# Will this change to a Trainium2 kernel pass its check?

The kernel runs 3 model parts in a row (tinyllama, hgrn, minicpm2) on the 8 cores of one Trainium2 chip. It is written with Tile and Bass and kept as a source tree under src/, which a build step joins into one file. The check builds it, runs it in the instruction-level simulator with the race detector on, and compares the outputs with a reference. The source before the change passes.

## The change

~~~diff
--- a/src/common/exchange.py
+++ b/src/common/exchange.py
@@ -6,6 +6,7 @@
 FROM_ALL = "recv3"
 DRAM = "dram"
 SLOTS = 64
+LOOSE = 6
 ROWS = "R p f -> S p R f"
 class Exchange:
     def __init__(self, cx, groups):
@@ -19,7 +20,7 @@
         self.todo = [name for name, _ in group]
         self._settle()
         landing = [self._landing(*tile) for _, tiles in group for tile in tiles]
-        slots = SLOTS if self.at == 0 else 2 * len(landing)
+        slots = SLOTS if self.at == 0 else 2 * len(group)
         self.opening = cx.tc.collective(replica_groups=GROUPS, shared_outs=landing, sems=slots, stream=f"group{self.at % 2}")
         self.cc = self.opening.__enter__()
         self.free = list(self.cc.sems)
@@ -37,7 +38,7 @@
         if not self.todo:
             self.opening.__exit__(None, None, None)
             self._open_next()
-    def _settle(self, loose=2):
+    def _settle(self, loose=LOOSE):
         for key in list(self.unread)[: max(len(self.unread) - loose, 0)]:
             cc, slot, count, sources = self.unread.pop(key)
             cc.wait_inc(slot, count, acquire_for_writing=sources, block_collective=True)
@@ -50,7 +51,7 @@
         cx.tc.add_manual_dep(gate.ins, instruction.ins.name, how, reason="one exchange after the other")
     def send(self, name, parts, form="repeat"):
         assert self.todo[0] == name, (self.todo, name)
-        self._settle(3)
+        self._settle()
         cc, arrived, read = self.cc, self.free.pop(), self.free.pop()
         total = 0
         for dst, src, pattern in parts:
--- a/src/hgrn/mlp.py
+++ b/src/hgrn/mlp.py
@@ -13,7 +13,7 @@
         for j in range(2):
             for side in range(2):
                 at = side * 512 + (i + j) * 128
-                last = matmul.accumulate(cx, [(ps[:, j, side], lambda k, at=at: cx.stream.ktile("wgu2", k, "wgu2_rest")[:, at : at + 128])], ktiles)
+                last = matmul.accumulate(cx, [(ps[:, j, side], lambda k, at=at: cx.stream.ktile("wgu2", k)[:, at : at + 128])], ktiles)
         waiting.append((i, ps))
         if i >= 2 * early:
             for j, ps in waiting:
@@ -45,7 +45,7 @@
         if tile in (1, 7):
             next(scale)
         at = side * 512 + i * 128
-        last = matmul.accumulate(cx, [(ps[:, side, i], lambda k: cx.stream.ktile("wgu2", k, "wgu2_rest")[:, at : at + 128])], ktiles)
+        last = matmul.accumulate(cx, [(ps[:, side, i], lambda k: cx.stream.ktile("wgu2", k)[:, at : at + 128])], ktiles)
     by = cx["row4" + part.name][:].unsqueeze(1).to_broadcast([128, 8, n])
     pre, side = cx.tile("pre", [128, 2, 4, n], F32), cx.tile("side", [128, 4, n], BF16)
     nc.vector.tensor_tensor(out=pre[:].rearrange("p s i t -> p (s i) t"), in0=ps[:].rearrange("p s i t -> p (s i) t"), in1=by, op=ALU.mult)
--- a/src/hgrn/plan.py
+++ b/src/hgrn/plan.py
@@ -8,14 +8,14 @@
     ("keep", 512, "gatesA", "proj2", 4), ("leave", 512, "gatesA", "gatesB", 2), ("feed", 512, "gatesA", "proj2", 4),
     ("lift2", 512, "gatesA", "gatesB", 2), ("side2", 256, "gatesA", "proj2", 4), ("trail", 512, "gatesA", "proj2", 4),
     ("z", 256, "gatesA", "mix", 6), ("z_fullA", 2048, "upA", "proj2"), ("z_halfA", 2304, "upA", "proj2"),
-    ("z_fullB", 2048, "gatesA", "proj2"), ("z_halfB", 2304, "gatesA", "proj2"), ("z_fullT", 384, "gatesA", "tail"), ("z_halfT", 448, "gatesA", "tail"),
-    ("z_fullD", 1664, "gatesA", "mix"), ("z_halfD", 1888, "gatesA", "mix"),
-    ("xn2", 1024, "proj2", "up3", 4), ("xg2", 512, "proj2", "mix", 4), ("xg2_allA", 4096, "gatesA", "tail"), ("xg2_allB", 4096, "gatesA", "scores"),
-    ("xg2_allT", 768, "gatesA", "tail"), ("xg2_allD", 3328, "gatesA", "proj3"),
+    ("z_fullB", 2048, "upA", "proj2"), ("z_halfB", 2304, "upA", "proj2"), ("z_fullT", 384, "upA", "tail"), ("z_halfT", 448, "upA", "tail"),
+    ("z_fullD", 1664, "upA", "mix"), ("z_halfD", 1888, "upA", "mix"),
+    ("xn2", 1024, "proj2", "up3", 4), ("xg2", 512, "proj2", "mix", 4), ("xg2_allA", 4096, "upA", "tail"), ("xg2_allB", 4096, "upA", "scores"),
+    ("xg2_allT", 768, "upA", "tail"), ("xg2_allD", 3328, "qkv3", "proj3"),
     ("row4", 512, "proj2", "proj3", 4), ("hid2", 1024, "proj2", "up3", 4),
     ("part2", 4096, "tail", "up3", 2), ("part2T", 768, "tail", "up3"),
-    ("recv2A", 4096, "gatesA", "up3"), ("recv2T", 768, "gatesA", "qkv3"), ("recv2B", 4096, "qkv3", "up3"), ("recv2D", 3328, "qkv3", "up3"),
-    ("y1", 1536, "proj2", "fin3"), ("landing", 4096, "qkv3", "fin3"), ("x3", 100, "proj2", "up3"), ("x3_all", 832, "gatesA", "qkv3"),
+    ("recv2A", 4096, "upA", "up3"), ("recv2T", 768, "upA", "qkv3"), ("recv2B", 4096, "qkv3", "up3"), ("recv2D", 3328, "qkv3", "up3"),
+    ("y1", 1536, "proj2", "fin3"), ("landing", 4096, "qkv3", "fin3"), ("x3", 100, "proj2", "up3"), ("x3_all", 832, "upA", "qkv3"),
 ]
 def rows_192(name):
     def fill(ins, t):
@@ -28,9 +28,8 @@
 LOADS = [
     Load("wg2", "proj", "gatesB", by_ktiles(KT, 640, 2, lambda ins: [(0, ins["hgrn_w_f"]), (256, ins["hgrn_w_u"]), (448, ins["hgrn_w_y"])])),
     Load("wp2", "proj", "mix", rows_192("hgrn_w_o_own")),
-    Load("wgu2", "upA", "proj3", _gate_up[:3]),
-    Load("wgu2_rest", "downB", "proj3", _gate_up[3:]),
-    Load("wd2", "downB", "up3", by_ktiles(4, 1536, 1, lambda ins: [(0, ins["hgrn_w_mdown"])])),
+    Load("wgu2", "downB", "proj3", _gate_up),
+    Load("wd2", "gatesB", "up3", by_ktiles(4, 1536, 1, lambda ins: [(0, ins["hgrn_w_mdown"])])),
 ]
 def join_ends(cx):
     for t in cx.stream.arrived["wg2"]:
--- a/src/minicpm2/plan.py
+++ b/src/minicpm2/plan.py
@@ -27,11 +27,11 @@
     return [(t[:], ins["minicpm2_w_down"].rearrange("(k p) n -> p k n", p=120))]
 LOADS = [
     Load("k_past", "upA", "proj2", _past("minicpm2_k_past")),
-    Load("wq3", "downB", "qkv3", by_ktiles(KT, 320, 4, lambda ins: [(at, ins["minicpm2_w_" + x]) for at, x in ((0, "q"), (192, "k"), (256, "v"))])),
-    Load("v_past", "gatesB", "mix", _past("minicpm2_v_past")),
-    Load("wp3", "gatesB", "proj3", rows_192("minicpm2_w_o_own")),
-    Load("wgu3", "tail", "up3", by_ktiles(KT, 960, 1, lambda ins: [(0, ins["minicpm2_w_gate"]), (480, ins["minicpm2_w_up"])])),
-    Load("wd3", "mix", "up3", [([120, 4, 1536], _down)]),
+    Load("wq3", "gatesB", "qkv3", by_ktiles(KT, 320, 4, lambda ins: [(at, ins["minicpm2_w_" + x]) for at, x in ((0, "q"), (192, "k"), (256, "v"))])),
+    Load("v_past", "tail", "mix", _past("minicpm2_v_past")),
+    Load("wp3", "tail", "proj3", rows_192("minicpm2_w_o_own")),
+    Load("wgu3", "qkv3", "up3", by_ktiles(KT, 960, 1, lambda ins: [(0, ins["minicpm2_w_gate"]), (480, ins["minicpm2_w_up"])])),
+    Load("wd3", "up3", "up3", [([120, 4, 1536], _down)]),
 ]
 EXCHANGES = {
     "m": [("m_full", "", [128, 8, SEQS], BF16), ("m_half", "", [128, 9, SEQS], BF16)],
--- a/src/schedule.py
+++ b/src/schedule.py
@@ -12,12 +12,14 @@
 BUFFERS = consts.BUFFERS + p1.BUFFERS + p2.BUFFERS + p3.BUFFERS + [b for load in LOADS for b in load.buffers()]
 EXCHANGES = p1.EXCHANGES | p2.EXCHANGES | p3.EXCHANGES
 GROUPS = (
-    ("mixA", "mixB", "mixC", "xg1A", "xg1 sums A", "xg1B", "xg1 sums B", "xg1C", "xg1 sums C"),
-    ("part1A", "y0gA", "y0g sums A", "part1B", "part1C", "y0gB", "zA", "y0g sums B", "y0gC", "y0g sums C"),
-    ("zB", "xg2A", "zT", "xg2 sums A", "xg2B", "xg2T", "xg2 sums T", "xg2 sums B", "zD", "part2T", "part2A", "x3", "y0", "xg2D", "xg2 sums D"),
-    ("part2B", "m", "x4", "part2D", "y1AB", "y2", "y1C"),
+    ("mixA", "mixB", "xg1A", "xg1 sums A", "mixC", "xg1B", "xg1 sums B", "xg1C", "xg1 sums C"),
+    (
+        "part1A", "y0gA", "y0g sums A", "part1B", "part1C", "y0gB", "y0g sums B", "zA", "y0gC", "y0g sums C", "zB", "zT",
+        "xg2A", "xg2 sums A", "xg2T", "xg2 sums T", "xg2B", "xg2 sums B", "zD", "part2T", "part2A", "x3",
+    ),
+    ("y0", "xg2D", "xg2 sums D", "part2B", "m", "x4", "part2D", "y1AB", "y2", "y1C"),
 )
-UP, DOWN, GATES = (6, 0, 1, 2), (3, 4, 5), (6, 0, 1, 2, 4)
+UP, DOWN = (6, 0, 1, 2), (3, 4, 5)
 ORDERED = {getattr(mybir.EngineType, e) for e in ("PE", "Activation", "DVE", "Pool", "SP")}
 def run(tc, ins, outs):
     places = arena.solve(BUFFERS)
@@ -47,22 +49,21 @@
     consts.build(cx)
     qkv1.prepare(cx)
     matmul.keep_warm(cx, 7168, 4)
-    attention.run(cx)
+    woven = attention.run(cx)
+    some(woven, 1)
     vectors.turn(cx)
     gates.prepare(cx)
     a, b, c = (project1.run(cx, chunk, n) for n, chunk in enumerate(ALL))
     cx.stream.hold(some(a, 1))
     cx.stream.feed("wgu1", count=2)
-    some(a, 2)
-    some(b, 2)
-    some(a, 1)
-    some(b, 1)
+    go(a, woven)
+    some(b, 3)
     some(c, 2)
     some(b, 1)
     some(c, 1)
     up, scale = mlp1.up_by_rows(cx, A, (3, 4, 5)), mlp1.row(cx, A)
     cx.stream.hold(some(up, 1))
-    cx.stream.feed("wgu1", "wd1", "wg2", "wp2", "wgu2", "k_past")
+    cx.stream.feed("wgu1", "wd1", "wg2", "wp2", "k_past")
     go(c)
     some(up, 6)
     some(scale, 1)
@@ -81,40 +82,42 @@
     up, summed = mlp1.up(cx, C, UP), finish1.reduce(cx, A, 3)
     some(up, 2)
     some(summed, 1)
-    go(up, summed)
+    cx.stream.hold(some(up, 1))
+    go(summed)
 def hgrn(cx):
-    cx.stream.feed("wgu2_rest", "wd2", "wq3")
+    cx.stream.feed("wgu2")
     p2.join_ends(cx)
     go(mlp1.down(cx, B, DOWN), mlp1.down(cx, C, DOWN))
-    go(gates.run(cx, A, GATES))
-    turning, summed = cache.turn(cx, (3, 5)), finish1.reduce(cx, B, 5)
+    gated, summed, turning = gates.run(cx, A, (6, 0, 1, 2, 4)), finish1.reduce(cx, B, 5), cache.turn(cx, (3, 5))
+    some(gated, 2)
     some(summed, 1)
-    go(scan.run(cx, A, [A]), summed)
-    some(turning, 5)
-    go(finish1.reduce(cx, C, 3))
-    some(turning, 5)
-    cx.stream.feed("v_past", "wp3")
-    go(gates.run(cx, B, GATES))
-    gated = gates.run(cx, C, (3, 5, 6, 0, 1))
+    go(gated, summed)
+    some(turning, 2)
+    go(scan.run(cx, A, [A]), finish1.reduce(cx, C, 3))
+    some(turning, 8)
+    gated = gates.run(cx, B, (6, 0, 1, 2, 4))
+    cx.stream.hold(some(gated, 1))
+    cx.stream.feed("wd2", "wq3")
+    go(gated)
+    a, b = project2.run(cx, A, A, 3), project2.run(cx, B, B, 4)
+    gated = gates.run(cx, C, (5, 6, 0, 1, 2))
+    some(a, 1)
     some(gated, 1)
     go(scan.run(cx, B, [B]), gated)
-    a, b = project2.run(cx, A, A, 2), project2.run(cx, B, B, 4)
-    some(a, 2)
     sent = scan.run(cx, C, [TAIL, BODY])
     some(sent, 1)
     go(a)
     qkv3.prepare(cx)
     go(turning)
-    some(b, 2)
-    t = project2.run(cx, TAIL, C, 6)
-    some(t, 2)
-    go(t, b)
+    some(b, 1)
+    go(project2.run(cx, TAIL, C, 6), b, sent)
     scale, up = mlp2.row(cx, A), mlp2.up(cx, A, (0, 1), early=1)
     some(scale, 1)
     some(up, 1)
-    go(scale, up, sent)
-    cx.stream.feed("wgu3")
+    go(scale, up)
     few, down = mlp2.few(cx, TAIL, (2, 3)), mlp2.down(cx, A, (4, 5, 6))
+    cx.stream.hold(some(few, 1))
+    cx.stream.feed("v_past", "wp3")
     go(few, down, finish2.reduce(cx, TAIL, TAIL, 2))
     d, scale, up = project2.run(cx, BODY, C, 6), mlp2.row(cx, B), mlp2.up(cx, B, (0, 1), early=1)
     some(scale, 1)
@@ -125,10 +128,10 @@
     return d, stored
 def minicpm2(cx, d, stored):
     asking, scored = qkv3.run(cx), scores.run(cx)
-    some(asking, 1)
+    cx.stream.hold(some(asking, 1))
+    cx.stream.feed("wgu3")
     go(d)
     go(stored, asking, scored)
-    cx.stream.feed("wd3")
     go(mlp2.down(cx, B, (4, 5, 6)), mix.run(cx))
     scale, up = mlp2.row(cx, BODY), mlp2.up(cx, BODY, (4, 5), early=1)
     some(scale, 1)
@@ -138,7 +141,10 @@
     stored = finish2.store(cx, (A, B), 3)
     some(stored, 1)
     matmul.keep_warm(cx, 1024, 3)
-    go(mlp3.up(cx), stored, mlp3.down(cx))
+    raised = mlp3.up(cx)
+    cx.stream.hold(some(raised, 1))
+    cx.stream.feed("wd3")
+    go(raised, stored, mlp3.down(cx))
     last = finish3.run(cx)
     some(last, 1)
     go(finish2.reduce(cx, BODY, BODY, 3))
--- a/src/tinyllama/attention.py
+++ b/src/tinyllama/attention.py
@@ -71,11 +71,14 @@
     b.send(cx.nc.vector.tensor_copy)
     c.peak(1)
     c.exponents(1)
+    c.normalise(0)
+    c.normalise(1)
+    yield
     for pair, copy in enumerate((cx.nc.vector.tensor_copy, cx.nc.scalar.copy)):
-        c.normalise(pair)
         c.flip(pair, copy)
         c.mix(pair)
     c.send(cx.nc.scalar.copy)
+    yield
 class Tile:
     def __init__(self, cx, t):
         self.cx, self.t, self.keys = cx, t, (t + 1) * 128
--- a/src/tinyllama/plan.py
+++ b/src/tinyllama/plan.py
@@ -7,11 +7,11 @@
     ("gain32", 64, "in", "attn"), ("wide", 1536, "in", "attn"), ("table", 1536, "in", "attn"), ("wkv", 4096, "in", "attn"),
     ("raw", 768, "in", "attn", 2), ("both", 1536, "in", "attn", 2), ("turned", 2304, "in", "attn"), ("v", 1152, "in", "attn"),
     ("p", 1536, "in", "attn", 4), ("pT", 1536, "in", "attn", 4),
-    ("mixT", 512, "in", "upA", 3), ("mix_all", 4096, "in", "proj", 3),
-    ("xn1", 1024, "proj", "gatesA", 3), ("xg1", 512, "proj", "downB", 3),
+    ("mixT", 512, "in", "upB", 3), ("mix_all", 4096, "in", "proj", 3),
+    ("xn1", 1024, "proj", "gatesA", 3), ("xg1", 512, "proj", "gatesA", 3),
     ("xg1_allA", 4096, "in", "upA"), ("xg1_allB", 4096, "in", "upB"), ("xg1_allC", 4096, "in", "upC"),
     ("row2", 512, "upA", "upC", 3), ("hid1A", 1536, "upA", "downA"), ("hid1B", 1536, "upB", "downB"), ("hid1C", 1536, "upC", "downB"),
-    ("part1", 4096, "downA", "gatesB", 2), ("recv1A", 4096, "upA", "upC"), ("recv1B", 4096, "upA", "gatesA"), ("recv1C", 4096, "upA", "gatesA"),
+    ("part1", 4096, "downA", "gatesB", 3), ("recv1A", 4096, "upA", "upC"), ("recv1B", 4096, "upA", "gatesA"), ("recv1C", 4096, "upA", "gatesA"),
     ("y0", 512, "upC", "qkv3", 3), ("y0g", 512, "upC", "tail", 3),
     ("y0g_allA", 4096, "upA", "gatesA"), ("y0g_allB", 4096, "upA", "gatesB"), ("y0g_allC", 4096, "upA", "gatesB"),
 ]
~~~

## Review

The change alters src/common/exchange.py, the plans, src/hgrn/mlp.py, src/schedule.py and src/tinyllama/attention.py. exchange.py holds the altered settling and slot count. How does it open groups, hand out semaphores, order the sends and settle the unread slots?

~~~text
$ cat -n src/common/exchange.py | sed -n '1,79p'
1	from concourse import mybir
2	from concourse.replica_groups import get_cc_xor_peer_info
3	from src.common.ctx import F32
4	GROUPS = [list(range(8))]
5	ARMS = 256
6	FROM_ALL = "recv3"
7	DRAM = "dram"
8	SLOTS = 64
9	ROWS = "R p f -> S p R f"
10	class Exchange:
11	    def __init__(self, cx, groups):
12	        self.cx, self.groups, self.at, self.todo, self.unread = cx, groups, -1, [], {}
13	        self._open_next()
14	    def _open_next(self):
15	        self.at += 1
16	        if self.at == len(self.groups):
17	            return
18	        cx, group = self.cx, self.groups[self.at]
19	        self.todo = [name for name, _ in group]
20	        self._settle()
21	        landing = [self._landing(*tile) for _, tiles in group for tile in tiles]
22	        slots = SLOTS if self.at == 0 else 2 * len(landing)
23	        self.opening = cx.tc.collective(replica_groups=GROUPS, shared_outs=landing, sems=slots, stream=f"group{self.at % 2}")
24	        self.cc = self.opening.__enter__()
25	        self.free = list(self.cc.sems)
26	    def _landing(self, buffer, chunk, shape, dtype):
27	        cx = self.cx
28	        if buffer != DRAM:
29	            tile = cx.tile(buffer, shape, dtype, chunk)
30	            if buffer == FROM_ALL:
31	                cx.nc.gpsimd.memset(tile[:], 0.0)
32	            return tile[:]
33	        cx.live[DRAM + chunk] = cx.nc.dram_tensor(f"landing_{chunk}", list(shape), dtype)
34	        return cx[DRAM + chunk][:, :, :]
35	    def _sent(self, name):
36	        assert self.todo.pop(0) == name, name
37	        if not self.todo:
38	            self.opening.__exit__(None, None, None)
39	            self._open_next()
40	    def _settle(self, loose=2):
41	        for key in list(self.unread)[: max(len(self.unread) - loose, 0)]:
42	            cc, slot, count, sources = self.unread.pop(key)
43	            cc.wait_inc(slot, count, acquire_for_writing=sources, block_collective=True)
44	    def finish(self):
45	        self._settle(0)
46	    def hold(self, instruction):
47	        cx = self.cx
48	        gate = cx.nc.gpsimd.memset(cx.tile("tiny", [1, 1], F32)[:], 0.0)
49	        how = mybir.DependencyInfo(mybir.DependencyClass.Sync, mybir.DependencyReason.DATA)
50	        cx.tc.add_manual_dep(gate.ins, instruction.ins.name, how, reason="one exchange after the other")
51	    def send(self, name, parts, form="repeat"):
52	        assert self.todo[0] == name, (self.todo, name)
53	        self._settle(3)
54	        cc, arrived, read = self.cc, self.free.pop(), self.free.pop()
55	        total = 0
56	        for dst, src, pattern in parts:
57	            total += cc.remote_dma_broadcast_einops(dst, src, remote_sem=arrived, local_sem=read, **{form: pattern})
58	        cc.wait_inc(arrived, total, acquire=[dst for dst, _, _ in parts])
59	        count = len(parts) * self.cx.nc.gpsimd.remote_dma_broadcast_local_sem_inc
60	        self.unread[name] = (cc, read, count, [src for _, src, _ in parts])
61	        self._sent(name)
62	    def send_192(self, name, full, half, sent_full, sent_half):
63	        self.send(name, [(full, sent_full, ROWS), (half[0:64, 1:9], sent_half, ROWS), (half[64:128, 0:8], sent_half, ROWS)])
64	    def send_words(self, name, dst, src):
65	        self.send(name, [(dst[:].bitcast(F32), src[:].bitcast(F32), ROWS)])
66	    def send_to_rank0(self, name, dst, slot, src):
67	        assert self.todo[0] == name, (self.todo, name)
68	        cx, cc, arrived = self.cx, self.cc, self.free.pop()
69	        for arm in cx.tc.SwitchCoreId([mybir.EngineType.Pool], n=ARMS):
70	            rank = arm.logical % 8
71	            peer = _route(arm, rank, 0)
72	            for to, what in zip(slot(rank), src):
73	                cc.remote_dma(to, what, remote_sem=arrived, pid=peer.peer_pid, routing_id=peer.peer_routing_id, dma_engine_mask=peer.peer_dma_mask)
74	            if rank == 0:
75	                engines = len(src) * sum(bin(_route(arm, r, 0).peer_dma_mask).count("1") for r in range(8))
76	                cc.wait_inc(arrived, engines, acquire=[dst])
77	        self._sent(name)
78	def _route(arm, sender, receiver):
79	    return get_cc_xor_peer_info(arm.logical - arm.logical % 8 + sender, sender ^ receiver, node_id_4=arm.node_id_4)
~~~

exchange.py line 54 pops two semaphores for each send, lines 40 to 43 settle the oldest unread sends beyond loose, and line 43 waits on the group object stored with the send. What order of work do lines 1 to 80 of src/schedule.py set around GROUPS, run and the tinyllama function?

~~~text
$ cat -n src/schedule.py | sed -n '1,80p'
1	from concourse import bass, mybir
2	from src.common import arena, consts, matmul, vectors
3	from src.common.chunks import A, ALL, B, BODY, C, TAIL
4	from src.common.ctx import BF16, F32, Ctx
5	from src.common.exchange import Exchange
6	from src.common.stream import Stream
7	from src.common.weave import run as go, some
8	from src.tinyllama import plan as p1, inputs, qkv as qkv1, attention, project as project1, mlp as mlp1, finish as finish1
9	from src.hgrn import plan as p2, gates, scan, project as project2, mlp as mlp2, finish as finish2
10	from src.minicpm2 import plan as p3, cache, qkv as qkv3, scores, mix, project as project3, mlp as mlp3, finish as finish3
11	LOADS = vectors.LOADS + p1.LOADS + p2.LOADS + p3.LOADS
12	BUFFERS = consts.BUFFERS + p1.BUFFERS + p2.BUFFERS + p3.BUFFERS + [b for load in LOADS for b in load.buffers()]
13	EXCHANGES = p1.EXCHANGES | p2.EXCHANGES | p3.EXCHANGES
14	GROUPS = (
15	    ("mixA", "mixB", "mixC", "xg1A", "xg1 sums A", "xg1B", "xg1 sums B", "xg1C", "xg1 sums C"),
16	    ("part1A", "y0gA", "y0g sums A", "part1B", "part1C", "y0gB", "zA", "y0g sums B", "y0gC", "y0g sums C"),
17	    ("zB", "xg2A", "zT", "xg2 sums A", "xg2B", "xg2T", "xg2 sums T", "xg2 sums B", "zD", "part2T", "part2A", "x3", "y0", "xg2D", "xg2 sums D"),
18	    ("part2B", "m", "x4", "part2D", "y1AB", "y2", "y1C"),
19	)
20	UP, DOWN, GATES = (6, 0, 1, 2), (3, 4, 5), (6, 0, 1, 2, 4)
21	ORDERED = {getattr(mybir.EngineType, e) for e in ("PE", "Activation", "DVE", "Pool", "SP")}
22	def run(tc, ins, outs):
23	    places = arena.solve(BUFFERS)
24	    with tc.tile_pool(name="arena", bufs=1) as sbuf, tc.psum_pool(name="banks", bufs=1) as psum:
25	        cx = Ctx(tc, dict(ins), outs, sbuf, psum, places)
26	        owned = bass.ds((cx.pid % 6) * 256, 256)
27	        for name in ("hgrn_w_o", "minicpm2_w_o"):
28	            cx.ins[name + "_own"] = cx.ins[name][:, owned]
29	        for name in vectors.OWNED:
30	            cx.ins[name + "_own"] = cx.ins[name][owned]
31	        cx.ins["tinyllama_x_own"] = cx.ins["tinyllama_x"][:, bass.ds(cx.pid * 256, 256)]
32	        cx.stream = Stream(cx, LOADS)
33	        with tc.manual_schedule(engines=ORDERED):
34	            start(cx)
35	            tinyllama(cx)
36	            minicpm2(cx, *hgrn(cx))
37	            cx.exchange.finish()
38	def start(cx):
39	    consts.warm(cx)
40	    consts.identity(cx, "ident", BF16)
41	    consts.identity(cx, "ident32", F32)
42	    inputs.load(cx)
43	    cx.stream.feed("vec_rows", "wo1", "x_own", "own_rows", "bias_o")
44	    cx.stream.feed("wgu1", count=8)
45	    cx.exchange = Exchange(cx, [[(name, EXCHANGES[name]) for name in group] for group in GROUPS])
46	def tinyllama(cx):
47	    consts.build(cx)
48	    qkv1.prepare(cx)
49	    matmul.keep_warm(cx, 7168, 4)
50	    attention.run(cx)
51	    vectors.turn(cx)
52	    gates.prepare(cx)
53	    a, b, c = (project1.run(cx, chunk, n) for n, chunk in enumerate(ALL))
54	    cx.stream.hold(some(a, 1))
55	    cx.stream.feed("wgu1", count=2)
56	    some(a, 2)
57	    some(b, 2)
58	    some(a, 1)
59	    some(b, 1)
60	    some(c, 2)
61	    some(b, 1)
62	    some(c, 1)
63	    up, scale = mlp1.up_by_rows(cx, A, (3, 4, 5)), mlp1.row(cx, A)
64	    cx.stream.hold(some(up, 1))
65	    cx.stream.feed("wgu1", "wd1", "wg2", "wp2", "wgu2", "k_past")
66	    go(c)
67	    some(up, 6)
68	    some(scale, 1)
69	    some(up, 2)
70	    go(scale)
71	    scale = mlp1.row(cx, B)
72	    some(up, 2)
73	    some(scale, 1)
74	    some(up, 3)
75	    go(scale, up)
76	    up, scale = mlp1.up(cx, B, UP), mlp1.row(cx, C)
77	    some(up, 1)
78	    some(scale, 1)
79	    some(up, 1)
80	    go(scale, up, mlp1.down(cx, A, DOWN))
~~~

What do lines 81 to 147 of src/schedule.py order for the hgrn and minicpm2 layers before the change?

~~~text
$ cat -n src/schedule.py | sed -n '81,147p'
81	    up, summed = mlp1.up(cx, C, UP), finish1.reduce(cx, A, 3)
82	    some(up, 2)
83	    some(summed, 1)
84	    go(up, summed)
85	def hgrn(cx):
86	    cx.stream.feed("wgu2_rest", "wd2", "wq3")
87	    p2.join_ends(cx)
88	    go(mlp1.down(cx, B, DOWN), mlp1.down(cx, C, DOWN))
89	    go(gates.run(cx, A, GATES))
90	    turning, summed = cache.turn(cx, (3, 5)), finish1.reduce(cx, B, 5)
91	    some(summed, 1)
92	    go(scan.run(cx, A, [A]), summed)
93	    some(turning, 5)
94	    go(finish1.reduce(cx, C, 3))
95	    some(turning, 5)
96	    cx.stream.feed("v_past", "wp3")
97	    go(gates.run(cx, B, GATES))
98	    gated = gates.run(cx, C, (3, 5, 6, 0, 1))
99	    some(gated, 1)
100	    go(scan.run(cx, B, [B]), gated)
101	    a, b = project2.run(cx, A, A, 2), project2.run(cx, B, B, 4)
102	    some(a, 2)
103	    sent = scan.run(cx, C, [TAIL, BODY])
104	    some(sent, 1)
105	    go(a)
106	    qkv3.prepare(cx)
107	    go(turning)
108	    some(b, 2)
109	    t = project2.run(cx, TAIL, C, 6)
110	    some(t, 2)
111	    go(t, b)
112	    scale, up = mlp2.row(cx, A), mlp2.up(cx, A, (0, 1), early=1)
113	    some(scale, 1)
114	    some(up, 1)
115	    go(scale, up, sent)
116	    cx.stream.feed("wgu3")
117	    few, down = mlp2.few(cx, TAIL, (2, 3)), mlp2.down(cx, A, (4, 5, 6))
118	    go(few, down, finish2.reduce(cx, TAIL, TAIL, 2))
119	    d, scale, up = project2.run(cx, BODY, C, 6), mlp2.row(cx, B), mlp2.up(cx, B, (0, 1), early=1)
120	    some(scale, 1)
121	    some(up, 1)
122	    go(scale, up)
123	    stored = finish1.store(cx, 5)
124	    some(stored, 1)
125	    return d, stored
126	def minicpm2(cx, d, stored):
127	    asking, scored = qkv3.run(cx), scores.run(cx)
128	    some(asking, 1)
129	    go(d)
130	    go(stored, asking, scored)
131	    cx.stream.feed("wd3")
132	    go(mlp2.down(cx, B, (4, 5, 6)), mix.run(cx))
133	    scale, up = mlp2.row(cx, BODY), mlp2.up(cx, BODY, (4, 5), early=1)
134	    some(scale, 1)
135	    some(up, 1)
136	    go(scale, up, project3.run(cx))
137	    go(mlp2.down(cx, BODY, (4, 5, 6)), finish2.reduce(cx, A, A, 1), finish2.reduce(cx, B, B, 2))
138	    stored = finish2.store(cx, (A, B), 3)
139	    some(stored, 1)
140	    matmul.keep_warm(cx, 1024, 3)
141	    go(mlp3.up(cx), stored, mlp3.down(cx))
142	    last = finish3.run(cx)
143	    some(last, 1)
144	    go(finish2.reduce(cx, BODY, BODY, 3))
145	    stored = finish2.store(cx, (C,), 2)
146	    some(stored, 1)
147	    go(last, stored)
~~~

src/schedule.py line 21 names the five engines whose instruction order line 33's manual_schedule fixes. How does src/common/ctx.py create or reuse a named tile?

~~~text
$ cat -n src/common/ctx.py | sed -n '1,28p'
1	from concourse import mybir
2	BF16, F32, I32 = mybir.dt.bfloat16, mybir.dt.float32, mybir.dt.int32
3	ALU, ACT = mybir.AluOpType, mybir.ActivationFunctionType
4	BANK = 2048
5	class Ctx:
6	    def __init__(self, tc, ins, outs, sbuf, psum, places):
7	        self.tc, self.nc, self.ins, self.outs = tc, tc.nc, ins, outs
8	        self.sbuf, self.psum, self.places = sbuf, psum, places
9	        self.live, self.turns = {}, {}
10	        self.pid = self.nc.sync.partition_id()
11	    def tile(self, name, shape, dtype, chunk=""):
12	        place = name + chunk if name + chunk in self.places else name
13	        offset, step, slots = self.places[place]
14	        turn = self.turns.get(place, 0)
15	        self.turns[place] = turn + 1
16	        size = 2 if dtype == BF16 else 4
17	        for n in shape[1:]:
18	            size *= n
19	        assert size <= step, f"{name}: {size} bytes in a buffer of {step}"
20	        t = self.sbuf.tile(list(shape), dtype, offset=offset + (turn % slots) * step, name=f"{name}{turn}")
21	        self.live[name + chunk] = t
22	        return t
23	    def __getitem__(self, name):
24	        return self.live[name]
25	    def bank(self, shape, dtype, ring):
26	        turn = self.turns.get(ring, 0)
27	        self.turns[ring] = turn + 1
28	        return self.psum.tile(list(shape), dtype, offset=ring[turn % len(ring)] * BANK, name=f"bank{ring[turn % len(ring)]}")
~~~

Which buffers, loads and exchange landings does src/hgrn/plan.py declare before the change, with their sizes and stages?

~~~text
$ cat -n src/hgrn/plan.py | sed -n '1,48p'
1	from src.common.chunks import A, B, BODY, TAIL
2	from src.common.ctx import BF16, F32
3	from src.common.stream import Load, by_ktiles
4	from src.hgrn.config import KT
5	BUFFERS = [
6	    ("half_bias", 8, "in", "gatesB"), ("ones_row", 256, "in", "mix"),
7	    ("row3", 512, "gatesA", "gatesB", 2), ("gate_pre", 512, "gatesA", "gatesB", 2), ("gate_tanh", 512, "gatesA", "gatesB", 2),
8	    ("keep", 512, "gatesA", "proj2", 4), ("leave", 512, "gatesA", "gatesB", 2), ("feed", 512, "gatesA", "proj2", 4),
9	    ("lift2", 512, "gatesA", "gatesB", 2), ("side2", 256, "gatesA", "proj2", 4), ("trail", 512, "gatesA", "proj2", 4),
10	    ("z", 256, "gatesA", "mix", 6), ("z_fullA", 2048, "upA", "proj2"), ("z_halfA", 2304, "upA", "proj2"),
11	    ("z_fullB", 2048, "gatesA", "proj2"), ("z_halfB", 2304, "gatesA", "proj2"), ("z_fullT", 384, "gatesA", "tail"), ("z_halfT", 448, "gatesA", "tail"),
12	    ("z_fullD", 1664, "gatesA", "mix"), ("z_halfD", 1888, "gatesA", "mix"),
13	    ("xn2", 1024, "proj2", "up3", 4), ("xg2", 512, "proj2", "mix", 4), ("xg2_allA", 4096, "gatesA", "tail"), ("xg2_allB", 4096, "gatesA", "scores"),
14	    ("xg2_allT", 768, "gatesA", "tail"), ("xg2_allD", 3328, "gatesA", "proj3"),
15	    ("row4", 512, "proj2", "proj3", 4), ("hid2", 1024, "proj2", "up3", 4),
16	    ("part2", 4096, "tail", "up3", 2), ("part2T", 768, "tail", "up3"),
17	    ("recv2A", 4096, "gatesA", "up3"), ("recv2T", 768, "gatesA", "qkv3"), ("recv2B", 4096, "qkv3", "up3"), ("recv2D", 3328, "qkv3", "up3"),
18	    ("y1", 1536, "proj2", "fin3"), ("landing", 4096, "qkv3", "fin3"), ("x3", 100, "proj2", "up3"), ("x3_all", 832, "gatesA", "qkv3"),
19	]
20	def rows_192(name):
21	    def fill(ins, t):
22	        src = ins[name]
23	        whole = src.rearrange("(c r) n -> r c n", r=192)
24	        pairs = src.rearrange("(j h r) n -> h r j n", h=2, r=192)
25	        return [(t[:, 0:8], whole[0:128]), (t[0:64, 8:12], pairs[0, 128:192]), (t[64:128, 8:12], pairs[1, 128:192])]
26	    return [([128, KT, 256], fill)]
27	_gate_up = by_ktiles(KT, 1024, 1, lambda ins: [(0, ins["hgrn_w_mgate"]), (512, ins["hgrn_w_mup"])])
28	LOADS = [
29	    Load("wg2", "proj", "gatesB", by_ktiles(KT, 640, 2, lambda ins: [(0, ins["hgrn_w_f"]), (256, ins["hgrn_w_u"]), (448, ins["hgrn_w_y"])])),
30	    Load("wp2", "proj", "mix", rows_192("hgrn_w_o_own")),
31	    Load("wgu2", "upA", "proj3", _gate_up[:3]),
32	    Load("wgu2_rest", "downB", "proj3", _gate_up[3:]),
33	    Load("wd2", "downB", "up3", by_ktiles(4, 1536, 1, lambda ins: [(0, ins["hgrn_w_mdown"])])),
34	]
35	def join_ends(cx):
36	    for t in cx.stream.arrived["wg2"]:
37	        cx.nc.scalar.copy(t[:, :, 192:256], t[:, :, 384:448])
38	def _part(c):
39	    return {
40	        "z": [("z_full", c.name, [128, 8, c.n], BF16), ("z_half", c.name, [128, 9, c.n], BF16)],
41	        "xg2": [("xg2_all", c.name, [128, 8, 2 * c.n], BF16)],
42	        "xg2 sums ": [("sums_all", "xg2" + c.name, [8, c.n], F32)],
43	        "part2": [("recv2", c.name, [128, 8, 2 * c.n], BF16)],
44	    }
45	EXCHANGES = {name + c.name: tiles for c in (A, B, TAIL, BODY) for name, tiles in _part(c).items()}
46	EXCHANGES["y1AB"] = [("dram", "y1AB", [8, 128, 512], BF16)]
47	EXCHANGES["y1C"] = [("landing", "y1C", [128, 8, 256], BF16)]
48	EXCHANGES["x3"] = [("x3_all", "", [128, 8, 50], BF16)]
~~~

With the sizes known, a hazard so far: a source tile overwritten before its later settling, with part2 having two slots in src/hgrn/plan.py line 16. Where are exchange sends called in src/?

~~~text
$ grep -rnE 'exchange\.|stream\.hold|stream\.feed' src
src/minicpm2/mix.py:39:    cx.exchange.send_192("m", cx["m_full"], cx["m_half"], mA[:], mB[:])
src/minicpm2/project.py:20:    cx.exchange.send_words("x4", cx["x4_all"], x4)
src/minicpm2/finish.py:7:    cx.exchange.send_to_rank0("y2", recv[:], lambda r: [recv[rows, r] for rows in groups], [cx["part3"][rows] for rows in groups])
src/schedule.py:37:            cx.exchange.finish()
src/schedule.py:43:    cx.stream.feed("vec_rows", "wo1", "x_own", "own_rows", "bias_o")
src/schedule.py:44:    cx.stream.feed("wgu1", count=8)
src/schedule.py:54:    cx.stream.hold(some(a, 1))
src/schedule.py:55:    cx.stream.feed("wgu1", count=2)
src/schedule.py:64:    cx.stream.hold(some(up, 1))
src/schedule.py:65:    cx.stream.feed("wgu1", "wd1", "wg2", "wp2", "wgu2", "k_past")
src/schedule.py:86:    cx.stream.feed("wgu2_rest", "wd2", "wq3")
src/schedule.py:96:    cx.stream.feed("v_past", "wp3")
src/schedule.py:116:    cx.stream.feed("wgu3")
src/schedule.py:131:    cx.stream.feed("wd3")
src/common/residual.py:19:    cx.exchange.send(name + chunk.name, [(every[:], sent[:].rearrange("p m t -> p (m t)"), ROWS)])
src/common/residual.py:27:    cx.exchange.send(f"{name} sums {chunk.name}", [(cx["sums_all" + name + chunk.name][:], sums[:], "R p f -> S (R p) f")])
src/common/residual.py:39:        cx.exchange.send_to_rank0(name, every[:, :, :], lambda r: [every[r]], [sent])
src/common/residual.py:44:        cx.exchange.send_to_rank0(name, every[:], lambda r: [every[:, r]], [sent])
src/tinyllama/inputs.py:5:    cx.stream.feed("x1", count=1)
src/tinyllama/inputs.py:6:    cx.stream.feed("gain1")
src/tinyllama/inputs.py:7:    cx.stream.feed("x1", count=1)
src/tinyllama/inputs.py:8:    cx.stream.feed("angles", "raw_kv", "x1", "wq")
src/tinyllama/mlp.py:55:    cx.exchange.send("part1" + chunk.name, [(recv[:], part[:].rearrange("p s m t -> p s (m t)"), "R p S f -> S p R f")], form="rearrange")
src/tinyllama/attention.py:119:        cx.exchange.send("mix" + chunk.name, [(cx["mix_all" + chunk.name][:], mixT[:].rearrange("p m t -> p (m t)"), ROWS)])
src/hgrn/mlp.py:37:    cx.exchange.send("part2" + part.name, [(recv[:], out[:].rearrange("p s m t -> p s (m t)"), "R p S f -> S p R f")], form="rearrange")
src/hgrn/finish.py:18:    cx.exchange.send_words("x3", cx["x3_all"], x3)
src/hgrn/scan.py:18:        cx.exchange.send_192("z" + name, cx["z_full" + name], cx["z_half" + name], *(z[:, tokens] for z in sent))
~~~

src/hgrn/mlp.py is where the change edits the wgu2 reads. In which order does mlp.py allocate, write and send part2, and on which engines?

~~~text
$ cat -n src/hgrn/mlp.py | sed -n '1,64p'
1	from src.common import glu, matmul, norm, pipeline
2	from src.common.ctx import ACT, ALU, BF16, F32
3	from src.hgrn.config import D, KT, OWNERS
4	def row(cx, whole):
5	    return norm.gathered_row(cx, cx["sums_allxg2" + whole.name][:OWNERS], D, "row4", (7,), whole.name)
6	def up(cx, part, ring, early=0):
7	    x, n = cx["xg2_all" + part.name], part.n
8	    hid = cx.tile("hid2", [128, 4, n], BF16, part.name)
9	    ktiles = [(k, x[:, k // 2, (k % 2) * n : (k % 2) * n + n]) for k in range(KT)]
10	    waiting = []
11	    for i in (0, 2):
12	        ps = cx.bank([128, 2, 2, n], F32, ring)
13	        for j in range(2):
14	            for side in range(2):
15	                at = side * 512 + (i + j) * 128
16	                last = matmul.accumulate(cx, [(ps[:, j, side], lambda k, at=at: cx.stream.ktile("wgu2", k, "wgu2_rest")[:, at : at + 128])], ktiles)
17	        waiting.append((i, ps))
18	        if i >= 2 * early:
19	            for j, ps in waiting:
20	                glu.gated(cx, ps[:], cx["row4" + part.name][:], hid[:, j : j + 2, :])
21	            waiting = []
22	        yield last
23	def down(cx, part, ring):
24	    hid, n = cx["hid2" + part.name], part.n
25	    out = cx.tile("part2", [128, 8, 2, n], BF16, part.name)
26	    cx.nc.gpsimd.memset(out[:, OWNERS:], 0.0)
27	    def weights(s, m, k):
28	        at = s * 256 + m * 128
29	        return cx.stream.ktile("wd2", k)[:, at : at + 128]
30	    used = [hid, *cx.stream.arrived["wd2"]]
31	    pipeline.sums(cx, "down2", [128, 2, n], ring, OWNERS, [(k, hid[:, k, :]) for k in range(4)], weights, used, (out, lambda s: out[:, s]))
32	    yield
33	    _send(cx, part, out)
34	    yield
35	def _send(cx, part, out):
36	    recv = cx["recv2" + part.name]
37	    cx.exchange.send("part2" + part.name, [(recv[:], out[:].rearrange("p s m t -> p s (m t)"), "R p S f -> S p R f")], form="rearrange")
38	def few(cx, part, banks):
39	    nc, x, n, scale = cx.nc, cx["xg2_all" + part.name], part.n, row(cx, part)
40	    hid = cx.tile("hid2", [128, 4, n], BF16, part.name)
41	    ktiles = [(k, x[:, k // 2, (k % 2) * n : (k % 2) * n + n]) for k in range(KT)]
42	    ps = cx.bank([128, 2, 4, n], F32, (banks[0],))
43	    for tile in range(8):
44	        side, i = tile // 4, tile % 4
45	        if tile in (1, 7):
46	            next(scale)
47	        at = side * 512 + i * 128
48	        last = matmul.accumulate(cx, [(ps[:, side, i], lambda k: cx.stream.ktile("wgu2", k, "wgu2_rest")[:, at : at + 128])], ktiles)
49	    by = cx["row4" + part.name][:].unsqueeze(1).to_broadcast([128, 8, n])
50	    pre, side = cx.tile("pre", [128, 2, 4, n], F32), cx.tile("side", [128, 4, n], BF16)
51	    nc.vector.tensor_tensor(out=pre[:].rearrange("p s i t -> p (s i) t"), in0=ps[:].rearrange("p s i t -> p (s i) t"), in1=by, op=ALU.mult)
52	    nc.scalar.activation(out=side[:], in_=pre[:, 0], func=ACT.Silu)
53	    nc.vector.tensor_tensor(out=hid[:], in0=side[:], in1=pre[:, 1], op=ALU.mult)
54	    yield last
55	    out = cx.tile("part2", [128, 8, 2, n], BF16, part.name)
56	    nc.gpsimd.memset(out[:, OWNERS:], 0.0)
57	    ps = cx.bank([128, OWNERS, 2, n], F32, (banks[1],))
58	    for s in range(OWNERS):
59	        for m in range(2):
60	            at = s * 256 + m * 128
61	            matmul.accumulate(cx, [(ps[:, s, m], lambda k: cx.stream.ktile("wd2", k)[:, at : at + 128])], [(k, hid[:, k, :]) for k in range(4)])
62	    nc.vector.tensor_copy(out[:, :OWNERS], ps[:])
63	    _send(cx, part, out)
64	    yield
~~~

part2A and part2D share slot 0, and mlp.py line 26 clears the part of part2D from OWNERS on, on Pool, before line 37's send, which first settles. In src/common/residual.py, lines 19 and 27 call send, which adds to the unread list, and lines 39 and 44 call send_to_rank0, which adds nothing to it. Which sends are settled ones, and which tiles are their sources?

~~~text
$ cat -n src/common/residual.py | sed -n '1,52p'
1	from concourse import mybir
2	from src.common import vectors
3	from src.common.ctx import ACT, ALU, BF16, F32
4	from src.common.exchange import DRAM, ROWS
5	def reduce_received(cx, received, residual, out, ring):
6	    nc, n = cx.nc, received.shape[2]
7	    ps = cx.bank([128, n], F32, ring)
8	    for r in range(8):
9	        nc.tensor.matmul(ps[:], lhsT=cx["ident"][:], rhs=received[:, r, :], start=r == 0, stop=r == 7)
10	    nc.vector.tensor_tensor(out=out, in0=ps[:].rearrange("p (m t) -> p m t", m=2), in1=residual, op=ALU.add)
11	def with_gain(cx, chunk, x, gain, name):
12	    n = chunk.n
13	    sent = cx.tile(name, [128, 2, n], BF16)
14	    g = vectors.columns(cx, gain, 2).unsqueeze(2).to_broadcast([128, 2, n])
15	    cx.nc.vector.tensor_tensor(out=sent[:], in0=x, in1=g, op=ALU.mult)
16	    return sent
17	def gather(cx, chunk, sent, name):
18	    every = cx[name + "_all" + chunk.name]
19	    cx.exchange.send(name + chunk.name, [(every[:], sent[:].rearrange("p m t -> p (m t)"), ROWS)])
20	def send_sums(cx, chunk, name):
21	    nc, n, sq = cx.nc, chunk.n, cx["sq" + name + chunk.name]
22	    ps = cx.bank([1, n], F32, (7,))
23	    for m in range(2):
24	        nc.tensor.matmul(ps[:], lhsT=cx["ones"][:], rhs=sq[:, m, :], start=m == 0, stop=m == 1)
25	    sums = cx.tile("sums", [1, n], F32)
26	    nc.vector.tensor_copy(sums[:], ps[:])
27	    cx.exchange.send(f"{name} sums {chunk.name}", [(cx["sums_all" + name + chunk.name][:], sums[:], "R p f -> S (R p) f")])
28	def store(cx, name, cols, out, owners, ring):
29	    nc, groups = cx.nc, len(cols)
30	    own = cx.tile("y_own", [128, groups, 256], BF16)
31	    for g, part in enumerate(cols):
32	        ps = cx.bank([128, 256], BF16, ring)
33	        for m in range(2):
34	            nc.tensor.transpose(ps[:, m * 128 : m * 128 + 128], part[:, m], cx["ident"][:])
35	        nc.scalar.copy(own[:, g, :], ps[:])
36	    sent = own[:].rearrange("p g c -> p (g c)")
37	    if DRAM + name in cx.live:
38	        every = cx[DRAM + name]
39	        cx.exchange.send_to_rank0(name, every[:, :, :], lambda r: [every[r]], [sent])
40	        out = out.rearrange("(g p) (r c) -> g r p c", p=128, r=owners)
41	        src = [every[:owners, :, g * 256 : g * 256 + 256] for g in range(groups)]
42	    else:
43	        every = cx["landing" + name]
44	        cx.exchange.send_to_rank0(name, every[:], lambda r: [every[:, r]], [sent])
45	        out = out.rearrange("(g p) (r c) -> g p r c", p=128, r=owners)
46	        src = [every[:, :owners, g * 256 : g * 256 + 256] for g in range(groups)]
47	    yield
48	    for arm in cx.tc.SwitchCoreId([mybir.EngineType.SP], n=128):
49	        if arm.logical % 8 == 0:
50	            for g in range(groups):
51	                nc.sync.dma_start(out=out[g], in_=src[g])
52	    yield
~~~

residual.py shows send_to_rank0 for stores, so y0 never enters unread. Which docs lines say when a tile with an explicit offset is released and what follows if it is used later?

~~~text
$ grep -rnE '(offset=|[Rr]eleas(e|ed|es)).*(tile|slot|last|overlap)|(tile|slot|overlap).*(releas|deadlock|offset=)' docs
(library or docs, not printed)
~~~

The docs search pointed to docs/trainium-docs/programming-models/02-tile.md lines 48 to 87 and 246. What does the page say about a write on bytes of an earlier tile that is still named later in the program?

~~~text
$ cat -n docs/trainium-docs/programming-models/02-tile.md | sed -n '46,66p'
(library or docs, not printed)
~~~

02-tile.md line 48 makes a first write wait for the earlier tile's last use. In which steps does src/tinyllama/project.py send xg1 and its sums, given mixC must now follow xg1A and xg1 sums A?

~~~text
$ cat -n src/tinyllama/project.py | sed -n '1,25p'
1	from src.common import matmul, residual
2	from src.common.ctx import ACT, BF16, F32
3	from src.tinyllama.config import KT
4	def run(cx, chunk, bank):
5	    nc, mix, own, n = cx.nc, cx["mix_all" + chunk.name], cx.stream.arrived["x_own"][0], chunk.n
6	    ps = cx.bank([128, 2, n], F32, (bank,))
7	    for m in range(2):
8	        nc.tensor.matmul(ps[:, m], lhsT=own[:, chunk.lo // 128, m * 128 : m * 128 + 128], rhs=cx["ident"][:], start=m == 0, stop=False)
9	    targets = [(ps[:, m], lambda k, m=m: cx.stream.ktile("wo1", k)[:, m * 128 : m * 128 + 128]) for m in range(2)]
10	    ktiles = [(k, mix[:, k // 2, (k % 2) * n : (k % 2) * n + n]) for k in range(KT)]
11	    yield matmul.accumulate(cx, targets, ktiles[:1], first=False, last=False)
12	    last = matmul.accumulate(cx, targets, ktiles[1:], first=False)
13	    sent = kept(cx, chunk, ps, "tinyllama_g_m", "xg1", "xn1")
14	    yield last
15	    residual.gather(cx, chunk, sent, "xg1")
16	    yield
17	    residual.send_sums(cx, chunk, "xg1")
18	    yield
19	def kept(cx, chunk, ps, gain, name, to):
20	    nc, n = cx.nc, chunk.n
21	    sent = residual.with_gain(cx, chunk, ps[:], gain, name)
22	    sq, xn = cx.tile("sq", [128, 2, n], BF16, name + chunk.name), cx.tile(to, [128, 2, n], F32, chunk.name)
23	    nc.scalar.activation(out=sq[:], in_=ps[:], func=ACT.Square)
24	    nc.scalar.copy(xn[:], ps[:])
25	    return sent
~~~

The change splits the last step of attention with yields and schedule.py advances it; attention's edited function sends mixC between its two new yields. How does src/common/weave.py interleave go(a, woven), and does some return the last yielded instruction used by the hold?

~~~text
$ cat -n src/common/weave.py | sed -n '1,9p'
1	def run(*stages):
2	    for stage in stages:
3	        for _ in stage:
4	            pass
5	def some(stage, units):
6	    out = None
7	    for _ in range(units):
8	        out = next(stage, None)
9	    return out
~~~

weave.py runs its stages one after the other, so go(a, woven) sends xg1A, its sums and then mixC, matching the new first group. The packing and SP queue order remain unproved. Does the build find the part2D memset waiting on a part2A wait traced behind it?

## Verdict

1. The change raises the settling slack from 2 or 3 to 6, regroups sends, moves loads, and gives part1 three slots. part2 keeps two (hgrn/plan.py line 16).
2. Before, the opening of the last group settled down to 2 (exchange.py lines 20 and 40), so part2A was settled several sends before part2D.
3. Now send settles to 6 and then adds its own entry. After x4 the unread list is part2A, x3, xg2D, xg2 sums D, part2B, m, x4. y0 goes through send_to_rank0 (residual.py lines 39 and 44) and adds nothing. part2A is therefore settled first inside the send of part2D.
4. hgrn/mlp.py lines 25 and 26 allocate part2D, the third turn and so slot 0 of part2A (ctx.py line 20), and clear its part from OWNERS on, on gpsimd. The send follows at line 33.
5. Tile makes a first write wait for the last use of the earlier tile (02-tile.md line 48). That use is the later Pool wait_inc naming part2A. schedule.py lines 21 and 33 keep Pool in program order: a cycle, likely refused.
6. weave.py and project.py close the mixC order.
7. Still open: arena packing and SP queue order. The part2 cycle weighs most.

Forecast: deadlock.

## The check

~~~text
tile_stack_tinyllama_hgrn_minicpm2.py: 42 modules, 1579 lines
E   concourse.bass_interp.DeadlockException: Deadlock detected!
E   Tile part22_4630 (needed by I-4631, InstMemset from src/hgrn/mlp.py:26) is waiting for a slot of tag 'offset=57408 bytes=3328 bufs=1 align_bytes=32' of pool 'arena' (bufs=1); live tiles on the bytes of that tag's free slots: part20_3433.
E   If tiles on the same bytes must be live at the same time, give one of them other bytes, for example with offset= or a larger ring window.
Core 0 deadlocked waiting for tile slot part22_4630 (space=SB, bytes=425984, tag=Some("offset=57408 bytes=3328 bufs=1 align_bytes=32_arena_95")) in I-4631
(cores stuck: [0]; every core's waits and its program are in check.log)
1 failed
~~~

## Finding the cause

The build stopped as expected: part2 turn 2 needs the slot that part2 turn 0 still holds, at mlp.py line 26. The unread list also reaches the run's end with xg2D, whose stage ends at mix. Does check.log print offsets or other live tiles?

~~~text
$ grep -rnE 'part2|xg2|sums|offset=|live tiles|y2' check.log
6770:Core 0 deadlocked waiting for tile slot part22_4630 (space=SB, bytes=425984, tag=Some("offset=57408 bytes=3328 bufs=1 align_bytes=32_arena_95")) in instruction I-4631
9196:I-3449: DVE TensorCopy no_sync_deps=[I-3448] out=[sym_ap(part20_3433)] in=[sym_ap(bank4_3435)]  update:S[down2_by_DVE]++1 layer=timed_kernel
9206:I-3459: ACT TensorCopy no_sync_deps=[I-3458] out=[sym_ap(part20_3433)] in=[sym_ap(bank5_3436)]  update:S[down2_by_ACT]++1 layer=timed_kernel
9216:I-3469: DVE TensorCopy no_sync_deps=[I-3468] out=[sym_ap(part20_3433)] in=[sym_ap(bank6_3437)]  update:S[down2_by_DVE]++1 layer=timed_kernel
9227:I-3480: ACT TensorCopy no_sync_deps=[I-3479] out=[sym_ap(part20_3433)] in=[sym_ap(bank4_3435)]  update:S[down2_by_ACT]++1 layer=timed_kernel
9238:I-3491: DVE TensorCopy no_sync_deps=[I-3490] out=[sym_ap(part20_3433)] in=[sym_ap(bank5_3436)]  update:S[down2_by_DVE]++1 layer=timed_kernel
9249:I-3502: ACT TensorCopy no_sync_deps=[I-3501] out=[sym_ap(part20_3433)] in=[sym_ap(bank6_3437)]  update:S[down2_by_ACT]++1 layer=timed_kernel
9695:I-4232: DVE TensorCopy no_sync_deps=[I-4231] out=[sym_ap(part21_4216)] in=[sym_ap(bank4_4218)]  update:S[down2_by_DVE]++1 layer=timed_kernel
9705:I-4242: ACT TensorCopy no_sync_deps=[I-4241] out=[sym_ap(part21_4216)] in=[sym_ap(bank5_4219)]  update:S[down2_by_ACT]++1 layer=timed_kernel
9715:I-4252: DVE TensorCopy no_sync_deps=[I-4251] out=[sym_ap(part21_4216)] in=[sym_ap(bank6_4220)]  update:S[down2_by_DVE]++1 layer=timed_kernel
9726:I-4263: ACT TensorCopy no_sync_deps=[I-4262] out=[sym_ap(part21_4216)] in=[sym_ap(bank4_4218)]  update:S[down2_by_ACT]++1 layer=timed_kernel
9737:I-4274: DVE TensorCopy no_sync_deps=[I-4273] out=[sym_ap(part21_4216)] in=[sym_ap(bank5_4219)]  update:S[down2_by_DVE]++1 layer=timed_kernel
9748:I-4285: ACT TensorCopy no_sync_deps=[I-4284] out=[sym_ap(part21_4216)] in=[sym_ap(bank6_4220)]  update:S[down2_by_ACT]++1 layer=timed_kernel
9762:I-4646: DVE TensorCopy no_sync_deps=[I-4645] out=[sym_ap(part22_4630)] in=[sym_ap(bank4_4632)]  update:S[down2_by_DVE]++1 layer=timed_kernel
9772:I-4656: ACT TensorCopy no_sync_deps=[I-4655] out=[sym_ap(part22_4630)] in=[sym_ap(bank5_4633)]  update:S[down2_by_ACT]++1 layer=timed_kernel
9782:I-4666: DVE TensorCopy no_sync_deps=[I-4665] out=[sym_ap(part22_4630)] in=[sym_ap(bank6_4634)]  update:S[down2_by_DVE]++1 layer=timed_kernel
9793:I-4677: ACT TensorCopy no_sync_deps=[I-4676] out=[sym_ap(part22_4630)] in=[sym_ap(bank4_4632)]  update:S[down2_by_ACT]++1 layer=timed_kernel
9804:I-4688: DVE TensorCopy no_sync_deps=[I-4687] out=[sym_ap(part22_4630)] in=[sym_ap(bank5_4633)]  update:S[down2_by_DVE]++1 layer=timed_kernel
9815:I-4699: ACT TensorCopy no_sync_deps=[I-4698] out=[sym_ap(part22_4630)] in=[sym_ap(bank6_4634)]  update:S[down2_by_ACT]++1 layer=timed_kernel
[cut]
~~~

After part2D the group holds stores through send_to_rank0, which settle nothing. In which order does src/minicpm2/mix.py allocate its tiles and send m, the send that would have to settle xg2D?

~~~text
$ cat -n src/minicpm2/mix.py | sed -n '1,39p'
1	from src.common import transpose
2	from src.common.ctx import ALU, BF16, F32
3	from src.minicpm2.config import BLOCKS, ROWS, SEQS
4	from src.minicpm2.plan import past
5	def run(cx):
6	    nc, p, new_v = cx.nc, cx["p3"], cx["new_v"]
7	    ps = cx.bank([128, BLOCKS, ROWS], BF16, (0,))
8	    for k in range(BLOCKS):
9	        transpose.to_bank(cx, ps[:, k, :], [(0, p[:, k * 128 : k * 128 + 128])])
10	    spread = cx.tile("spread3", [ROWS, SEQS], BF16)
11	    nc.vector.tensor_tensor(out=spread[:], in0=cx["own3"][:], in1=p[:, 640:641].to_broadcast([ROWS, SEQS]), op=ALU.mult)
12	    new = cx.bank([SEQS, ROWS], BF16, (1,))
13	    transpose.to_bank(cx, new, [(0, spread[:])])
14	    pT, p_new = cx.tile("pT3", [128, BLOCKS, ROWS], BF16), cx["p_new"]
15	    nc.vector.tensor_copy(pT[:], ps[:])
16	    nc.scalar.copy(p_new[:SEQS], new[:])
17	    yield
18	    out = cx.bank([128, 6, 64], F32, (6,))
19	    nc.vector.memset(out[:], 0.0)
20	    for q in range(6):
21	        for k in range(BLOCKS + 1):
22	            for i in range(4):
23	                b = 4 * q + i
24	                weights, values = (pT[:, k], past(cx, "v_past", b, k)) if k < BLOCKS else (p_new, new_v[:])
25	                nc.tensor.matmul(out[32 * i : 32 * i + 3, q, :], lhsT=weights[:, 3 * b : 3 * b + 3], rhs=values, start=k == 0, stop=k == BLOCKS)
26	    yield
27	    _send(cx, out)
28	def _send(cx, out):
29	    nc = cx.nc
30	    m4 = cx.tile("m4", [128, 6, 64], BF16)
31	    nc.vector.tensor_copy(m4[:], out[:])
32	    ps = cx.bank([64, 6, 128], BF16, (0,))
33	    for q in range(6):
34	        transpose.to_bank(cx, ps[:, q, :], [(0, m4[:, q, :])])
35	    mA, mB = cx.tile("mA", [128, SEQS], BF16), cx.tile("mB", [64, SEQS], BF16)
36	    for g, to in enumerate((mA[0:64], mA[64:128], mB[:])):
37	        src = ps[:].rearrange("p q (i r) -> p q i r", r=32)[:, :, :, g]
38	        nc.vector.tensor_copy(to.rearrange("p (q i) -> p q i", i=4), src)
39	    cx.exchange.send_192("m", cx["m_full"], cx["m_half"], mA[:], mB[:])
~~~

In which step does src/minicpm2/project.py allocate xn3 and sq3 of stage proj3, before or after it sends x4?

~~~text
$ cat -n src/minicpm2/project.py | sed -n '1,21p'
1	from src.common import matmul, norm
2	from src.common.ctx import ACT, ALU, BF16, F32
3	from src.common.chunks import TAIL
4	from src.hgrn.project import ktiles
5	from src.minicpm2.config import DEPTH, SEQS
6	def run(cx):
7	    nc, y = cx.nc, cx["y1"]
8	    banks = [cx.bank([128, SEQS], F32, (1 + m,)) for m in range(2)]
9	    targets = [(banks[m][:], lambda k, m=m: cx.stream.ktile("wp3", k)[:, m * 128 : m * 128 + 128]) for m in range(2)]
10	    for target in targets:
11	        matmul.accumulate(cx, [target], ktiles(cx["m_full"], cx["m_half"]))
12	    yield
13	    xn, x4 = cx.tile("xn3", [128, 2, SEQS], F32), cx["x4"]
14	    sq = cx.tile("sq3", [128, 2, SEQS], BF16)
15	    for m in range(2):
16	        nc.vector.scalar_tensor_tensor(out=xn[:, m, :], in0=banks[m][:], scalar=DEPTH, in1=y[:, m, TAIL.lo : TAIL.lo + TAIL.n], op0=ALU.mult, op1=ALU.add)
17	        nc.vector.tensor_copy(x4[:, m * 24 : m * 24 + 24], xn[:, m, :])
18	        nc.scalar.activation(out=sq[:, m, :], in_=xn[:, m, :], func=ACT.Square)
19	    norm.square_sums(cx, sq[:], x4[0:SEQS, 48:50].bitcast(F32), (3,))
20	    cx.exchange.send_words("x4", cx["x4_all"], x4)
21	    yield
~~~

Which tiles does src/minicpm2/finish.py write at the last stage while part2D may still stand unread, and does it settle anything?

~~~text
$ cat -n src/minicpm2/finish.py | sed -n '1,23p'
1	from src.common.ctx import BF16, F32
2	from src.minicpm2.config import KT, SEQS
3	def run(cx):
4	    nc, x = cx.nc, cx["x4_all"]
5	    recv = cx["recv3"]
6	    groups = [slice(32 * i, 32 * i + SEQS) for i in range(4)]
7	    cx.exchange.send_to_rank0("y2", recv[:], lambda r: [recv[rows, r] for rows in groups], [cx["part3"][rows] for rows in groups])
8	    yield
9	    ps = cx.bank([128, 384], F32, (1,))
10	    def add(r):
11	        nc.tensor.matmul(ps[:], lhsT=cx["ident"][:], rhs=recv[:, r, :], start=r == 0, stop=r == 7)
12	    add(0)
13	    for k in range(KT):
14	        i, at = k // 3, (k % 3) * 128
15	        lhsT = x[:, k // 2, (k % 2) * 24 : (k % 2) * 24 + 24]
16	        nc.tensor.matmul(ps[32 * i : 32 * i + SEQS, at : at + 128], lhsT=lhsT, rhs=cx["ident"][:], start=False, stop=False)
17	    for r in range(1, 8):
18	        add(r)
19	    y = cx.tile("y2", [128, 384], BF16)
20	    nc.vector.tensor_copy(y[:], ps[:])
21	    for i in range(4):
22	        nc.sync.dma_start(out=cx.outs[2][:, i * 384 : i * 384 + 384], in_=y[32 * i : 32 * i + SEQS, :])
23	    yield
~~~

project.py lines 13 to 20 allocate xn3 before sending x4, mix.py line 39 sends m before that, and finish.py settles nothing. A looseness of 2 in the last group settles part2A at xg2 sums D and xg2D at m, without moving any buffer. Does the whole check pass then?

The message names part2 turn 2, needed by the memset at src/hgrn/mlp.py line 26, waiting for bytes still held by part2 turn 0. part2 has two slots, so part2D takes the bytes of part2A. The last use of part2A is the Pool wait_inc that _settle traces. With LOOSE = 6 in send, the list after x4 is part2A, x3, xg2D, xg2 sums D, part2B, m and x4, so part2A is settled only inside the send of part2D, after that memset on Pool. Pool keeps program order under manual_schedule, hence a cycle. The line that set it off is the send's self._settle(), which was self._settle(3). After part2D no send settles, so a slack of 6 would also leave xg2D unread past its stage mix.

~~~diff
--- a/src/common/exchange.py
+++ b/src/common/exchange.py
@@ -51,7 +51,7 @@
         cx.tc.add_manual_dep(gate.ins, instruction.ins.name, how, reason="one exchange after the other")
     def send(self, name, parts, form="repeat"):
         assert self.todo[0] == name, (self.todo, name)
-        self._settle()
+        self._settle(LOOSE if self.at < len(self.groups) - 1 else 2)
         cc, arrived, read = self.cc, self.free.pop(), self.free.pop()
         total = 0
         for dst, src, pattern in parts:
~~~

The build likely gets past the part2D memset, because part2A is settled inside the send of xg2 sums D. The slack of six stays for the first two groups and the placement of buffers is unchanged. The run on 8 cores likely passes; an error not yet visible behind the build stop remains possible.

~~~text
tile_stack_tinyllama_hgrn_minicpm2.py: 42 modules, 1579 lines
Relative error of output 0 in the simulator: 5.338e-03
Relative error of output 1 in the simulator: 7.062e-03
Relative error of output 2 in the simulator: 7.231e-03
1 passed
~~~

## Why

The change raised the slack that `send` passes to `Exchange._settle` (src/common/exchange.py) from three to six. part2 has two slots, so part2D, its third tile, takes part2A's bytes. Counting the sends, part2A's `wait_inc` was then traced inside part2D's send, after the Pool memset at src/hgrn/mlp.py line 26. src/schedule.py lists Pool in `manual_schedule`, so the memset waited for a use that Pool's order placed behind it. The build stopped there: part2 turn 2 needed bytes that turn 0 still held. With a slack of 2 in the last group's sends, and nothing else altered, the check passed. That run does not isolate part2A's wait from the others moved with it.

In these versions, the build failed where part2A's settling wait was traced after part2D's first write on the same bytes, and held where it was traced before.

Read before the verdict: src/common/exchange.py:1-79, src/schedule.py:1-80, src/schedule.py:81-147, src/common/ctx.py:1-28, src/hgrn/plan.py:1-48, src/hgrn/mlp.py:1-64, src/common/residual.py:1-52, docs/trainium-docs/programming-models/02-tile.md:46-66, src/tinyllama/project.py:1-25, src/common/weave.py:1-9.
